# Will this change to a Trainium2 kernel pass its check?

The kernel runs 3 model parts in a row (sana, mpt1b, qwenmoe) on the 8 cores of one Trainium2 chip. It is written with Tile and Bass and kept as a source tree under src/, which a build step joins into one file. The check builds it, runs it in the instruction-level simulator with the race detector on, and compares the outputs with a reference. The source before the change passes.

## The change

~~~diff
--- a/src/mpt1b/out.py
+++ b/src/mpt1b/out.py
@@ -1,7 +1,7 @@
 from src.common import rank0
 from src.common.base import ALU, BF16, F32, P
 from src.common.stream import DESCRIPTOR
-from src.mpt1b.config import COLS, SLOTS
+from src.mpt1b.config import COLS
 from src.mpt1b.mlp import received
 def reduce(kn, s):
     acc, got = kn.psum("aux", [P, COLS], F32), received(kn, s)
@@ -11,9 +11,9 @@
     kn.nc.vector.tensor_tensor(out=y[:], in0=kn["m_x2", s][:], in1=acc[:], op=ALU.add)
 def rows(kn, s):
     return kn["g1"][:, s, 0:16, :].rearrange("p k t -> p (k t)")
-def send_rows(kn):
-    parts = [(lambda r, s=s: rows(kn, s)[:, COLS * r : COLS * (r + 1)], kn["y1", s][:]) for s in range(SLOTS)]
-    rank0.send(kn, parts, [rows(kn, s) for s in range(SLOTS)])
+def send_rows(kn, slots):
+    parts = [(lambda r, s=s: rows(kn, s)[:, COLS * r : COLS * (r + 1)], kn["y1", s][:]) for s in slots]
+    rank0.send(kn, parts, [rows(kn, s) for s in slots])
 def store(kn, s):
     kn.nc.sync.dma_start(out=kn.outs[1][s * P : (s + 1) * P, :], in_=rows(kn, s), max_dma_last_dim=DESCRIPTOR)
 
--- a/src/sana/plan.py
+++ b/src/sana/plan.py
@@ -3,8 +3,8 @@
 PLACES = {
     "sana_wk": ("r1", 0, 1), "sana_wv": ("r1", QKV, 1), "sana_wq": ("r1", 2 * QKV, 1),
     "sana_wo": ("r2", 0, 1), "sana_wup": ("r2", W, 1), "sana_wdown": ("r2", 2 * W, 1),
-    "sana_k": ("b", 0, 1), "sana_v": ("b", 2304, 1), "cols": ("b", 0, 5),
-    "sana_qt": ("b", 5120, 2), "state": ("b", 6656, 1), "key_sum": ("b", 7424, 1), "den": ("b", 7456, 2), "scaled": ("b", 7520, 1),
+    "sana_k": ("b", 0, 1), "sana_v": ("b", 2304, 1), "cols": ("kt", 8832, 5),
+    "sana_qt": ("b", 5120, 2), "state": ("b", 6656, 1), "key_sum": ("b", 7424, 1), "den": ("b", 7456, 2), "scaled": ("kt", 7680, 1),
     "xn": ("c", 0, 2), "res": ("c", 0, 1), "x3": ("c", 4480, 1),
     "rows0": ("c", 6720, 1), "rows1": ("c", 7488, 1), "rows2": ("c", 8256, 1), "rows3": ("c", 9024, 1), "rows4": ("c", 9792, 1),
     "mix3": ("a", 0, 1), "by_core": ("b", 8640, 1), "keep_last": ("b", 8672, 1), "sana_g_m": ("d", 0, 1), "sana_b_m": ("d", 576, 1), "x_own": ("kt", 0, 1), "b_o": ("kt", 2240, 1),
--- a/src/schedule.py
+++ b/src/schedule.py
@@ -81,6 +81,7 @@
     accs, ps = {0: mpt_qkv.begin(kn, 0)}, {}
     kn.stream.hold("m_begin", 0)
     kn.stream.load(mpt_loads.output(kn) + mpt_loads.up(kn))
+    kn.stream.later(mpt_loads.down(kn))
     qk = {0: mpt_qkv.finish(kn, 0, accs[0])}
     attend.slope_rows(kn)
     for s in range(3):
@@ -88,29 +89,32 @@
             accs[s + 1] = mpt_qkv.begin(kn, s + 1)
         mpt_qkv.turn_qk(kn, s, qk[s])
         ps[s] = [attend.scores(kn, s, h) for h in range(2)]
+        if s == 0:
+            oproj.project_out(kn, 3)
+            kn.stream.drip("o", 3, count=2)
+        if s == 1:
+            up.send_normal(kn, 3, up.second_norm(kn, 3))
         if s < 2:
             qk[s + 1] = mpt_qkv.finish(kn, s + 1, accs[s + 1])
             attend.send_mix(kn, s, ps[s])
-        if s == 0:
-            oproj.project_out(kn, 3)
-        if s == 1:
-            up.send_normal(kn, 3, up.second_norm(kn, 3))
+    hidden = up.up(kn, 3)
+    kn.stream.drip("up", 3)
+    attend.send_mix(kn, 2, ps[2])
     mpt_oproj.project(kn, 0)
-    attend.send_mix(kn, 2, ps[2])
-    hidden = up.up(kn, 3)
-    for s in range(1, 3):
-        mpt_oproj.project(kn, s)
+    up.send_hidden(kn, 3, hidden)
+    mpt_oproj.project(kn, 1)
+    kn.stream.drip("m_o", 1, count=2)
+    mpt_oproj.project(kn, 2)
     norms.send_normal(kn, "m_h2", 0, norms.second(kn, 0))
-    up.send_hidden(kn, 3, hidden)
+    down.down(kn, 3)
     for s in range(1, 3):
         norms.send_normal(kn, "m_h2", s, norms.second(kn, s))
+    kn.stream.drip("down", 3, count=3)
     hs = {0: mpt_mlp.up(kn, 0)}
     kn.stream.hold("m_up", 0, 0)
-    kn.stream.load(mpt_loads.down(kn))
     kn.stream.load(keys.load(kn, i) for i in range(4))
     kn.stream.load(q_loads.small(kn))
     kn.stream.load(q_loads.qkv(kn))
-    down.down(kn, 3)
     down.send_rows(kn)
     hs[1] = mpt_mlp.up(kn, 1)
     mpt_mlp.turn_hidden(kn, 0, hs[0])
@@ -136,18 +140,20 @@
     mpt_mlp.turn_hidden(kn, 2, hidden)
     q_qkv.rotate(kn)
     q_attend.new_score(kn)
-    mpt_mlp.down(kn, 2)
     q_qkv.masked(kn)
     out.reduce(kn, 1)
+    mpt_mlp.down(kn, 2)
+    out.send_rows(kn, (0, 1))
     scores = q_attend.scores(kn)
     q_attend.softmax(kn, scores)
+    q_attend.values(kn)
+    q_oproj.project(kn)
+    for s in range(2):
+        out.store(kn, s)
     out.reduce(kn, 2)
-    q_attend.values(kn)
-    out.send_rows(kn)
-    q_oproj.project(kn)
-    for s in range(3):
-        out.store(kn, s)
+    out.send_rows(kn, (2,))
     q_oproj.finish(kn)
+    out.store(kn, 2)
 def run(kn):
     with kn.tc.manual_schedule():
         head(kn)
~~~

## Review

The diff moves cols to region kt at 8832 and scaled to kt at 7680 in src/sana/plan.py, and moves the calls around them in src/schedule.py. Which entries across src place tiles in region kt, and at which offsets, and where is the region's size set?

~~~text
$ grep -rnE '"kt"' src
src/mpt1b/plan.py:7:    "m_x2": ("c", 0, 1), "y1": ("b", 9728, 3), "m_rows": ("kt", 4096, 2), "m_cols": ("kt", 5120, 5),
src/qwenmoe/plan.py:4:    "key_t": ("kt", 0, 1), "k_raw": ("a", 0, 4), "values": ("x", 0, 1), "q_ht": ("st", 2112, 1),
src/sana/plan.py:10:    "mix3": ("a", 0, 1), "by_core": ("b", 8640, 1), "keep_last": ("b", 8672, 1), "sana_g_m": ("d", 0, 1), "sana_b_m": ("d", 576, 1), "x_own": ("kt", 0, 1), "b_o": ("kt", 2240, 1),
src/memory.py:8:    "kt": 16384,
~~~

The grep lists the entries in kt: m_rows at 4096, m_cols at 5120 with 5 slots, key_t at 0, x_own at 0 and b_o at 2240, and src/memory.py line 8 gives kt 16384. From that result, how does src/memory.py place tiles in regions, and does it order one tenant of a byte range after another?

~~~text
$ cat -n src/memory.py | sed -n '1,75p'
1	from src.mpt1b.plan import PLACES as MPT1B
2	from src.qwenmoe.plan import PLACES as QWENMOE
3	from src.sana.plan import PLACES as SANA
4	REGIONS = {
5	    "g0": 20480,
6	    "g1": 20480,
7	    "x": 17920,
8	    "kt": 16384,
9	    "st": 2624,
10	    "r1": 32768,
11	    "r2": 32768,
12	    "r3": 24576,
13	    "r4": 8192,
14	    "con": 3712,
15	    "a": 8192,
16	    "b": 11264,
17	    "c": 10560,
18	    "d": 2688,
19	}
20	COMMON = {
21	    "g0": ("g0", 0, 1), "g1": ("g1", 0, 1), "x": ("x", 0, 1), "stats": ("st", 0, 1),
22	    "ident": ("con", 0, 1), "block": ("con", 256, 1), "causal": ("con", 512, 1),
23	    "vec_rows": ("con", 768, 1), "ln1_vec": ("con", 1024, 1), "ln_stats": ("con", 1184, 2),
24	    "sum16": ("con", 1440, 1), "odd16": ("con", 1472, 1), "ones": ("con", 1504, 1), "half": ("con", 1536, 1),
25	    "stat_out": ("con", 1568, 6), "mean_var": ("con", 1760, 4), "rstd": ("con", 1888, 2),
26	}
27	PLACES = COMMON | SANA | MPT1B | QWENMOE
28	BANKS = {"acc": (0, 4), "tp": (4, 2), "aux": (6, 2)}
~~~

src/memory.py merges the three plans into byte offsets per region and gives PSUM banks acc four, tp two and aux two; it shows no ordering of tenants. From the diff hunks, what is the order of calls in src/schedule.py lines 26 to 105, including the lines between the hunks?

~~~text
$ cat -n src/schedule.py | sed -n '26,105p'
26	    qkv.keys_values(kn, (0, 1), [((0, 1), xs, (("act", "dve"), ("act",)))], between)
27	    load(oproj.residual_loads(kn))
28	    load(loads.output(kn))
29	    load(up.vector_loads(kn))
30	    load(loads.up(kn))
31	    load(loads.down(kn))
32	    for prepare in (state.prepare, mix.prepare, down.prepare, keys.prepare, attend.prepare, kn.const.attention):
33	        prepare(kn)
34	    load(norms.gain_loads(kn) + attend.slope_loads(kn))
35	    qkv.keys_values(kn, (2, 3), [((2, 3), later, (("act", "dve"),))])
36	def sana(kn):
37	    drip = kn.stream.drip
38	    kn.stream.later(mpt_loads.qkv(kn))
39	    mixes = {}
40	    qkv.prepare_rows(kn)
41	    oproj.residual(kn)
42	    qs = {0: qkv.queries(kn, 0)}
43	    state.collect(kn)
44	    kn.const.sequences(kn)
45	    for s in range(1, 4):
46	        qs[s] = qkv.queries(kn, s)
47	        if s > 1:
48	            mix.send_mix(kn, s - 2, mix.turn_mix(kn, mixes[s - 2]))
49	        mixes[s - 1] = mix.mix(kn, s - 1, qkv.turn_queries(kn, qs[s - 1]))
50	    mix.send_mix(kn, 2, mix.turn_mix(kn, mixes[2]))
51	    mixes[3] = mix.mix(kn, 3, qkv.turn_queries(kn, qs[3]))
52	    oproj.project_out(kn, 0)
53	    last = mix.turn_mix(kn, mixes[3], "mix3")
54	    oproj.project_out(kn, 1)
55	    up.send_normal(kn, 0, up.second_norm(kn, 0))
56	    oproj.project_out(kn, 2)
57	    drip("o", 2)
58	    for s in range(1, 3):
59	        up.send_normal(kn, s, up.second_norm(kn, s))
60	    hs = {0: up.up(kn, 0), 1: up.up(kn, 1)}
61	    drip("up", 0)
62	    up.send_hidden(kn, 0, hs[0])
63	    hs[2] = up.up(kn, 2)
64	    drip("up", 1)
65	    up.send_hidden(kn, 1, hs[1])
66	    up.send_hidden(kn, 2, hs[2])
67	    drip("up", 2)
68	    down.down(kn, 0)
69	    down.down(kn, 1)
70	    drip("down", 0)
71	    norms.send_normal(kn, "h1", 0, norms.first(kn, 0))
72	    down.down(kn, 2)
73	    drip("down", 2)
74	    for s in range(1, 3):
75	        norms.send_normal(kn, "h1", s, norms.first(kn, s))
76	    mix.send_mix(kn, 3, last)
77	def mpt1b(kn):
78	    turn_keys = iter(zip(range(keys.CHUNKS), ("act", "dve") * 4))
79	    mpt_qkv.prepare(kn)
80	    mpt_oproj.prepare(kn)
81	    accs, ps = {0: mpt_qkv.begin(kn, 0)}, {}
82	    kn.stream.hold("m_begin", 0)
83	    kn.stream.load(mpt_loads.output(kn) + mpt_loads.up(kn))
84	    qk = {0: mpt_qkv.finish(kn, 0, accs[0])}
85	    attend.slope_rows(kn)
86	    for s in range(3):
87	        if s < 2:
88	            accs[s + 1] = mpt_qkv.begin(kn, s + 1)
89	        mpt_qkv.turn_qk(kn, s, qk[s])
90	        ps[s] = [attend.scores(kn, s, h) for h in range(2)]
91	        if s < 2:
92	            qk[s + 1] = mpt_qkv.finish(kn, s + 1, accs[s + 1])
93	            attend.send_mix(kn, s, ps[s])
94	        if s == 0:
95	            oproj.project_out(kn, 3)
96	        if s == 1:
97	            up.send_normal(kn, 3, up.second_norm(kn, 3))
98	    mpt_oproj.project(kn, 0)
99	    attend.send_mix(kn, 2, ps[2])
100	    hidden = up.up(kn, 3)
101	    for s in range(1, 3):
102	        mpt_oproj.project(kn, s)
103	    norms.send_normal(kn, "m_h2", 0, norms.second(kn, 0))
104	    up.send_hidden(kn, 3, hidden)
105	    for s in range(1, 3):
~~~

src/schedule.py shows up.send_hidden for sequence 3 after the Mpt1b projections, and a stream with hold, load, later and drip. From the three plans named in the kt result, which tiles lie in each region, with what offset and slot count, in all plan files?

~~~text
$ grep -rnE '": \("' src
src/mpt1b/plan.py:3:    "mpt1b_q": ("r3", 0, 1), "mpt1b_k": ("r3", ROWS, 1), "mpt1b_v": ("r3", 2 * ROWS, 1), "mpt1b_o": ("r4", 0, 1),
src/mpt1b/plan.py:4:    "mpt_up": ("r1", 0, 1), "mpt_down": ("r2", 0, 1),
src/mpt1b/plan.py:5:    "m_qk": ("b", 0, 2), "m_v": ("b", 2048, 1), "m_kt": ("b", 3584, 1), "m_qt": ("b", 5120, 3), "m_p": ("b", 6656, 4), "m_pt": ("b", 9728, 2),
src/mpt1b/plan.py:6:    "m_hid": ("b", 0, 2), "m_hid_t": ("b", 4096, 2), "m_part": ("r4", 0, 2),
src/mpt1b/plan.py:7:    "m_x2": ("c", 0, 1), "y1": ("b", 9728, 3), "m_rows": ("kt", 4096, 2), "m_cols": ("kt", 5120, 5),
src/mpt1b/plan.py:8:    "slope": ("con", 1952, 1), "slope_row": ("con", 1984, 1), "place": ("con", 2496, 1),
src/mpt1b/plan.py:9:    "m_max": ("con", 3264, 4), "m_sum": ("con", 3392, 4), "m_rstd": ("con", 3520, 6), "gains": ("d", 1152, 1),
src/qwenmoe/scratch.py:4:    "q": ("g1", 0, (16, 2, 128), BF16), "v": ("g1", 512, (16, 256), BF16), "masked": ("g1", 1024, (128, 2, 16, 16), BF16),
src/qwenmoe/scratch.py:5:    "pt": ("g1", 2048, (128, 4, 16), BF16), "mix": ("g1", 2176, (128, 2, 16), BF16), "diag": ("g1", 2240, (16, 2, 16), BF16),
src/qwenmoe/scratch.py:6:    "small": ("g1", 2304, (16, 6, 2), F32), "cross": ("g1", 2560, (16, 4, 128), F32),
src/qwenmoe/scratch.py:7:    "qk": ("g0", 0, (16, 4, 128), F32), "turned": ("g0", 2048, (16, 4, 128), F32),
src/qwenmoe/scratch.py:8:    "part": ("g0", 0, (16, 2048), BF16), "rows": ("g1", 0, (16, 2048), BF16),
src/qwenmoe/plan.py:3:    "qwenmoe_q": ("r3", 0, 1), "qwenmoe_k": ("r3", ROWS, 1), "qwenmoe_v": ("r3", 2 * ROWS, 1), "q_wo": ("r1", 0, 1),
src/qwenmoe/plan.py:4:    "key_t": ("kt", 0, 1), "k_raw": ("a", 0, 4), "values": ("x", 0, 1), "q_ht": ("st", 2112, 1),
src/qwenmoe/plan.py:5:    "q_rows": ("c", 6720, 1), "q_cols": ("c", 7744, 1), "q_bias": ("b", 8192, 1), "q_cos": ("d", 0, 1), "q_sin": ("d", 256, 1), "q_p": ("con", 1984, 1), "sum_tmp": ("con", 768, 1), "eye16": ("con", 768, 1),
src/sana/plan.py:4:    "sana_wk": ("r1", 0, 1), "sana_wv": ("r1", QKV, 1), "sana_wq": ("r1", 2 * QKV, 1),
src/sana/plan.py:5:    "sana_wo": ("r2", 0, 1), "sana_wup": ("r2", W, 1), "sana_wdown": ("r2", 2 * W, 1),
src/sana/plan.py:6:    "sana_k": ("b", 0, 1), "sana_v": ("b", 2304, 1), "cols": ("b", 0, 5),
src/sana/plan.py:7:    "sana_qt": ("b", 5120, 2), "state": ("b", 6656, 1), "key_sum": ("b", 7424, 1), "den": ("b", 7456, 2), "scaled": ("b", 7520, 1),
src/sana/plan.py:8:    "xn": ("c", 0, 2), "res": ("c", 0, 1), "x3": ("c", 4480, 1),
src/sana/plan.py:9:    "rows0": ("c", 6720, 1), "rows1": ("c", 7488, 1), "rows2": ("c", 8256, 1), "rows3": ("c", 9024, 1), "rows4": ("c", 9792, 1),
src/sana/plan.py:10:    "mix3": ("a", 0, 1), "by_core": ("b", 8640, 1), "keep_last": ("b", 8672, 1), "sana_g_m": ("d", 0, 1), "sana_b_m": ("d", 576, 1), "x_own": ("kt", 0, 1), "b_o": ("kt", 2240, 1),
src/memory.py:21:    "g0": ("g0", 0, 1), "g1": ("g1", 0, 1), "x": ("x", 0, 1), "stats": ("st", 0, 1),
src/memory.py:22:    "ident": ("con", 0, 1), "block": ("con", 256, 1), "causal": ("con", 512, 1),
src/memory.py:23:    "vec_rows": ("con", 768, 1), "ln1_vec": ("con", 1024, 1), "ln_stats": ("con", 1184, 2),
src/memory.py:24:    "sum16": ("con", 1440, 1), "odd16": ("con", 1472, 1), "ones": ("con", 1504, 1), "half": ("con", 1536, 1),
src/memory.py:25:    "stat_out": ("con", 1568, 6), "mean_var": ("con", 1760, 4), "rstd": ("con", 1888, 2),
~~~

The same diff hunks use kn.stream.later, drip, hold and load, which the schedule lines also show. Which lines of src define and use these functions, and with which names and counts do other callers hold or drip?

~~~text
$ grep -rnE 'def (later|drip|hold|load|tile|place|psum|send|expect)\b|drip\(|\.hold\(|\.later\(|"cols"|"scaled"' src
src/qwenmoe/keys.py:8:def load(kn, i):
src/sana/mix.py:23:def turn_mix(kn, rows, name="cols"):
src/sana/plan.py:6:    "sana_k": ("b", 0, 1), "sana_v": ("b", 2304, 1), "cols": ("b", 0, 5),
src/sana/plan.py:7:    "sana_qt": ("b", 5120, 2), "state": ("b", 6656, 1), "key_sum": ("b", 7424, 1), "den": ("b", 7456, 2), "scaled": ("b", 7520, 1),
src/sana/up.py:18:    part, h = kn.tile("scaled", [P, COLS], F32), kn["rows"].next()
src/sana/up.py:23:    send(kn, ("h2", s), kn["g1"][:, s], turn(kn, h, "cols", 3, "act", ways=2), tail=TAIL, spread=16)
src/sana/up.py:30:    send(kn, ("hid", s), kn["g0"][:, s], turn(kn, h[:, 0:COLS], "cols", 4, "dve", ways=4), spread=HID_P // 8)
src/sana/ln1.py:7:def load(kn, s):
src/schedule.py:38:    kn.stream.later(mpt_loads.qkv(kn))
src/schedule.py:57:    drip("o", 2)
src/schedule.py:61:    drip("up", 0)
src/schedule.py:64:    drip("up", 1)
src/schedule.py:67:    drip("up", 2)
src/schedule.py:70:    drip("down", 0)
src/schedule.py:73:    drip("down", 2)
src/schedule.py:82:    kn.stream.hold("m_begin", 0)
src/schedule.py:108:    kn.stream.hold("m_up", 0, 0)
src/common/rank0.py:8:def send(kn, parts, buffers):
src/common/arena.py:12:    def tile(self, name, shape, dtype, part=None, at=0):
src/common/arena.py:19:    def psum(self, tag, shape, dtype):
src/common/stream.py:13:    def load(self, pieces, queue=None):
src/common/stream.py:25:    def hold(self, *event):
src/common/stream.py:27:    def later(self, pieces):
src/common/stream.py:29:    def drip(self, *event, count=1):
src/common/stream.py:32:            self.hold(*event)
src/common/order.py:3:def hold(kn, engine, event, reason):
src/common/columns.py:6:def send(kn, key, dst, cols, tail=0, spread=0):
src/common/exchange.py:17:    def send(self, key, dst, src, pattern, sizes=None, spread="repeat"):
src/build.py:158:def load(name):
src/build.py:181:    def place(name):
~~~

The greps list the tile placements and show later and drip in src/common/stream.py lines 27 to 32; scaled and cols are used in src/sana/up.py lines 18 to 30. From the drip calls in the diff, what do hold, later and drip wait on, and on which queue?

~~~text
$ cat -n src/common/stream.py | sed -n '1,45p'
1	from src.common.base import BF16, P
2	from src.common.order import hold
3	RING = 12
4	DESCRIPTOR = 1024
5	def cut(src):
6	    run = 2 * src.shape[-1]
7	    return {"max_dma_last_dim": DESCRIPTOR} if run > DESCRIPTOR and run % DESCRIPTOR == 0 else {}
8	class Stream:
9	    def __init__(self, kn):
10	        self.kn, self.tc, self.nc, self.turn = kn, kn.tc, kn.nc, 0
11	        self.waiting = []
12	        self.ring = [kn.tc.alloc_semaphore(f"stream{i}") for i in range(RING)]
13	    def load(self, pieces, queue=None):
14	        queue = queue or self.nc.sync
15	        pieces = list(pieces)
16	        for at in range(0, len(pieces), RING):
17	            group = pieces[at : at + RING]
18	            sems = [self.ring[(self.turn + i) % RING] for i in range(len(group))]
19	            self.turn += len(group)
20	            done = {(sem, 16 * len(loads)): [tile] for sem, (tile, loads) in zip(sems, group)}
21	            with self.tc.tile_critical(done=done):
22	                for sem, (_, loads) in zip(sems, group):
23	                    for dst, src in loads:
24	                        queue.dma_start(out=dst, in_=src, **cut(src)).then_inc(sem, 16)
25	    def hold(self, *event):
26	        hold(self.kn, self.nc.sync, self.kn[("event", *event)], "loads keep clear of the exchange")
27	    def later(self, pieces):
28	        self.waiting += pieces
29	    def drip(self, *event, count=1):
30	        now, self.waiting = self.waiting[:count], self.waiting[count:]
31	        if now:
32	            self.hold(*event)
33	            self.load(now)
34	class Weights:
35	    def __init__(self, kn, name, cuts, columns):
36	        self.cuts, self.tiles = list(zip(cuts, cuts[1:])), []
37	        for i, (a, b) in enumerate(self.cuts):
38	            self.tiles.append(kn.arena.tile(name, [P, b - a, columns], BF16, part=i, at=a * columns * 2))
39	        kn.kept[name] = self
40	    def __getitem__(self, k):
41	        return next(t[:, k - a, :] for (a, b), t in zip(self.cuts, self.tiles) if a <= k < b)
42	    def pieces(self, loads):
43	        return [(t, list(loads(a, b, t))) for (a, b), t in zip(self.cuts, self.tiles)]
44	def piece(tile, *loads):
45	    return tile, list(loads)
~~~

Those greps also showed src/sana/up.py as the file that takes the tile scaled at line 18 and turns into cols at lines 23 and 30. What is the size of scaled, and which engines and rows tiles do second_norm, up and send_hidden use?

~~~text
$ cat -n src/sana/up.py | sed -n '1,45p'
1	from src.common import norm
2	from src.common.base import ACTF, ALU, BF16, F32, P
3	from src.common.columns import send, turn
4	from src.common.rows import spread_own
5	from src.common.split import TAIL
6	from src.sana.config import COLS, EPS, HID_P
7	from src.sana.project import project
8	def vector_loads(kn):
9	    out = []
10	    for key in ("g_m", "b_m"):
11	        t = kn.keep(f"sana_{key}", [P, COLS], BF16)
12	        out.append((t, spread_own(kn, t, kn.ins[f"sana_{key}"])))
13	    return out
14	def second_norm(kn, s):
15	    dve, x2 = kn.nc.vector, kn["res", s][:]
16	    mv, r = norm.gathered(kn, ("x2", s)), kn.tile("rstd", [P, 1], F32)
17	    norm.rstd(kn, r[:], mv[:, 1:2], EPS)
18	    part, h = kn.tile("scaled", [P, COLS], F32), kn["rows"].next()
19	    dve.scalar_tensor_tensor(out=part[:], in0=x2, scalar=mv[:, 0:1], in1=kn["sana_g_m"][:], op0=ALU.subtract, op1=ALU.mult)
20	    dve.scalar_tensor_tensor(out=h[:, 0:COLS], in0=part[:], scalar=r[:], in1=kn["sana_b_m"][:], op0=ALU.mult, op1=ALU.add)
21	    return h
22	def send_normal(kn, s, h):
23	    send(kn, ("h2", s), kn["g1"][:, s], turn(kn, h, "cols", 3, "act", ways=2), tail=TAIL, spread=16)
24	def up(kn, s):
25	    acc = project(kn, "up", kn["g1"], kn["sana_wup"], s, [P] * 16 + [96, 97])
26	    h = kn["rows"].next()
27	    kn.nc.scalar.activation(out=h[:, 0:COLS], in_=acc[:], func=ACTF.Gelu_apprx_tanh)
28	    return h
29	def send_hidden(kn, s, h):
30	    send(kn, ("hid", s), kn["g0"][:, s], turn(kn, h[:, 0:COLS], "cols", 4, "dve", ways=4), spread=HID_P // 8)
~~~

Stream shows Weights calling kn.arena.tile when built, later only appending pieces, and drip holding the SP queue on an event before loading. From that arena call, what does src/common/arena.py check, and does it order tenants?

~~~text
$ cat -n src/common/arena.py | sed -n '1,60p'
1	import concourse.bass as bass
2	from src.common.base import width
3	BANK = 2048
4	class Arena:
5	    def __init__(self, tc, stack, regions, places, banks):
6	        self.start, at = {}, 0
7	        for name, size in regions.items():
8	            self.start[name], at = (at, size), at + size
9	        self.places, self.banks = places, banks
10	        self.sbuf = stack.enter_context(tc.sbuf_pool(name="arena", bufs=1))
11	        self.bank = stack.enter_context(tc.tile_pool(name="banks", bufs=1, space=bass.MemoryType.PSUM))
12	    def tile(self, name, shape, dtype, part=None, at=0):
13	        region, offset, bufs = self.places[name]
14	        start, size = self.start[region]
15	        slot = -(-width(shape, dtype) // 32) * 32
16	        assert offset + at + bufs * slot <= size, f"{name}: {offset + at} + {bufs} x {slot} bytes in {region} of {size}"
17	        tag = name if part is None else f"{name}_{part}"
18	        return self.sbuf.tile(shape, dtype, name=tag, tag=tag, bufs=bufs, offset=start + offset + at)
19	    def psum(self, tag, shape, dtype):
20	        first, bufs = self.banks[tag]
21	        assert width(shape, dtype) <= BANK, f"{tag}: {shape} is more than a bank"
22	        return self.bank.tile(shape, dtype, name=tag, tag=tag, bufs=bufs, offset=first * BANK)
~~~

The diff adds kn.stream.later(mpt_loads.down(kn)) and the drips of 2, 1, 2 and 3 pieces. Which lines of src/mpt1b set the cuts and columns of the Weights objects, the width ROWS, and the events that hold waits on?

~~~text
$ grep -rnE 'Weights\(|\.pieces\(|^(QKV|W|ROWS|COLS|HID_P|DIM|SLOTS|CUTS|[A-Z_]*CUTS?[A-Z_]*)\b.* = |^[A-Z_, ]+ = .*[0-9]|"event"' src
src/mpt1b/config.py:1:D = 2048
src/mpt1b/config.py:2:KT = 16
src/mpt1b/config.py:3:HEADS, E = 2, 128
src/mpt1b/config.py:4:COLS = HEADS * E
src/mpt1b/config.py:5:UP = 1024
src/mpt1b/config.py:6:SLOTS = 3
src/mpt1b/config.py:7:EPS = 1e-5
src/mpt1b/config.py:8:SCALE = 0.088388348
src/mpt1b/mlp.py:5:HALF = 512
src/mpt1b/mlp.py:11:        kn.kept["event", "m_up", s, i] = accumulate(kn, lhs, [(a[:], [w[k][:, i * HALF : (i + 1) * HALF] for k in range(KT)])])
src/mpt1b/plan.py:1:ROWS = 16 * 256 * 2
src/mpt1b/loads.py:7:    return Weights(kn, f"{layer}_{name}", cuts, COLS).pieces(lambda a, b, t: [(t[:], w[:, a:b, :])])
src/mpt1b/loads.py:12:    return Weights(kn, "mpt1b_o", (0, 8, KT), COLS).pieces(lambda a, b, t: [(t[:], src[:, a:b, :])])
src/mpt1b/loads.py:15:    return Weights(kn, "mpt_up", range(0, KT + 1, step), UP).pieces(lambda a, b, t: [(t[:], w[:, a:b, :])])
src/mpt1b/loads.py:18:    return Weights(kn, "mpt_down", range(UP // P + 1), D).pieces(lambda a, b, t: [(t[:], src[:, a:b, :])])
src/mpt1b/attend.py:5:ROWS = 33
src/mpt1b/qkv.py:10:    kn.kept["event", "m_begin", s] = multiply(kn, s, accs, range(KT // 2))
src/mpt1b/qkv.py:17:    kn.kept["event", "m_qkv", s] = multiply(kn, s, accs, range(KT // 2, KT))
src/mpt1b/oproj.py:11:    kn.kept["event", "m_o", s] = accumulate(kn, [kn["g0"][:, s, k, :] for k in range(KT)], [(acc[:], [w[k] for k in range(KT)])])
src/main.py:10:SETS = 45
src/qwenmoe/norm.py:5:ROWS = 32
src/qwenmoe/config.py:1:D = 2048
src/qwenmoe/config.py:2:KT = 16
src/qwenmoe/config.py:3:SEQS = 16
src/qwenmoe/config.py:4:HEADS, E = 2, 128
src/qwenmoe/config.py:5:COLS = HEADS * E
src/qwenmoe/config.py:6:PAST = 256
src/qwenmoe/config.py:8:EPS = 1e-6
src/qwenmoe/config.py:9:SCALE = 0.088388348
src/qwenmoe/config.py:10:TOKENS = slice(1, 32, 2)
src/qwenmoe/scratch.py:2:SIZE = {F32: 4, BF16: 2}
src/qwenmoe/plan.py:1:ROWS = 16 * 256 * 2
src/qwenmoe/loads.py:11:    return Weights(kn, "q_wo", (0, 1, 2), D).pieces(lambda a, b, t: [(t[:], src[:, a:b, :])])
src/qwenmoe/oproj.py:7:CHUNK = 512
src/qwenmoe/keys.py:4:STEP, CHUNKS = 8, 8
src/sana/config.py:2:D = 2240
src/sana/config.py:3:SLOTS = (128, 256, 384, 0)
src/sana/config.py:4:KT = 18
src/sana/config.py:5:HEADS, E = 9, 32
src/sana/config.py:7:COLS = 280
(74 lines in all)
~~~

The arena checks an SBUF tile against its region's end and a PSUM tile against the bank's size, and holds no code that orders tenants; src/mpt1b/loads.py line 18 cuts mpt_down into eight pieces. From the attend calls that the diff reorders around project_out(3) and second_norm(3), which tiles, PSUM tags and engines do scores and send_mix use?

~~~text
$ cat -n src/mpt1b/attend.py | sed -n '1,55p'
1	from src.common import softmax, transpose
2	from src.common.base import BF16, F32, P
3	from src.common.columns import send
4	from src.mpt1b.config import HEADS, SLOTS
5	ROWS = 33
6	def slope_loads(kn):
7	    slope = kn.keep("slope", [ROWS, HEADS], BF16)
8	    kn.nc.gpsimd.memset(slope[:], 0.0)
9	    return [(slope, [(slope[p : p + 1, :], kn.ins["mpt1b_slope"][:].unsqueeze(0)) for p in (0, 32)])]
10	def prepare(kn):
11	    place = kn.keep("place", [ROWS, SLOTS, P], BF16)
12	    kn.nc.gpsimd.memset(place[:], 0.0)
13	    for p, pattern in ((0, [[0, SLOTS], [1, P]]), (32, [[P, SLOTS], [0, P]])):
14	        kn.nc.gpsimd.iota(place[p : p + 1, :, :], pattern=pattern, base=0, channel_multiplier=0, allow_small_or_imprecise_dtypes=True)
15	def slope_rows(kn):
16	    row = kn.keep("slope_row", [ROWS, HEADS, P], BF16)
17	    kn.nc.vector.tensor_copy(out=row[:], in_=kn["slope"][:].unsqueeze(2).to_broadcast([ROWS, HEADS, P]))
18	def scores(kn, s, h):
19	    nc, n = kn.nc, (s + 1) * P
20	    sc = kn.psum("aux", [P, n], F32)
21	    nc.tensor.matmul(sc[:], lhsT=kn["m_qt", s][:, h, :], rhs=kn["m_kt"][:, h, 0:n], start=True, stop=False)
22	    nc.tensor.matmul(sc[:], lhsT=kn["slope_row"][:, h, :], rhs=kn["place"][:].rearrange("p a b -> p (a b)")[:, 0:n], start=False, stop=False)
23	    nc.tensor.matmul(sc[:, n - P : n], lhsT=kn.const.ident[:], rhs=kn.const.causal[:], start=False, stop=True)
24	    p = kn.tile("m_p", [P, n], BF16)
25	    softmax.rows(kn, p[:], sc[:])
26	    return p
27	def values(kn, s, h, p, out):
28	    ps = transpose.blocks(kn, p, s + 1)
29	    pt = kn.tile("m_pt", [P, s + 1, P], BF16)
30	    kn.evac.copy(pt[:], ps[:], ("act", "dve")[h])
31	    for r in range(s + 1):
32	        v = kn["m_v"][:, r, h * P : (h + 1) * P]
33	        kn.nc.tensor.matmul(out, lhsT=v, rhs=pt[:, r, :], start=r == 0, stop=r == s)
34	def send_mix(kn, s, ps):
35	    acc = kn.psum("acc", [P, HEADS, P], F32)
36	    for h, p in enumerate(ps):
37	        values(kn, s, h, p, acc[:, h, :])
38	    mix = kn.tile("m_cols", [P, HEADS, P], BF16)
39	    kn.evac.copy(mix[:], acc[:], "act")
40	    send(kn, ("m_mix", s), kn["g0"][:, s], mix)
~~~

The lines show m_cols slots of 512 bytes, so five end at 7680, while scores use aux and send_mix uses acc. From kn.psum there and received in the diff: how many acc banks does mpt_qkv.begin hold across project_out(3), and where do received(2) and Qwen's received lie in g0?

~~~text
$ grep -rnE 'psum\(|received\(|accs = |, kn\["g[01]"\]|return kn\["g[01]"\]|SIZE\[' src
src/mpt1b/mlp.py:7:    halves = [kn.psum("acc", [P, HALF], F32) for _ in range(2)]
src/mpt1b/mlp.py:25:        acc = kn.psum("acc", [P, HALF], F32)
src/mpt1b/mlp.py:28:    got = received(kn, s)
src/mpt1b/mlp.py:31:def received(kn, s):
src/mpt1b/mlp.py:32:    return kn["g0"][:, s, 0:16, :].rearrange("p (r c) t -> p r (c t)", c=2)
src/mpt1b/attend.py:20:    sc = kn.psum("aux", [P, n], F32)
src/mpt1b/attend.py:35:    acc = kn.psum("acc", [P, HEADS, P], F32)
src/mpt1b/attend.py:40:    send(kn, ("m_mix", s), kn["g0"][:, s], mix)
src/mpt1b/qkv.py:9:    accs = [kn.psum("acc", [P, COLS], F32) for _ in range(3)]
src/mpt1b/out.py:7:    acc, got = kn.psum("aux", [P, COLS], F32), received(kn, s)
src/mpt1b/out.py:13:    return kn["g1"][:, s, 0:16, :].rearrange("p k t -> p (k t)")
src/mpt1b/norms.py:16:    send(kn, (key, s), kn["g1"][:, s], turn(kn, h, "m_cols", 2, "act", ways=2), spread=16)
src/mpt1b/oproj.py:9:    acc = kn.psum("acc", [P, COLS], F32)
src/qwenmoe/scratch.py:18:    at //= SIZE[dtype]
src/qwenmoe/attend.py:10:    sc, qm = kn.psum("aux", [SEQS, HEADS, PAST], F32), scratch.view(kn, "masked")
src/qwenmoe/attend.py:34:    pe, ps = kn.nc.tensor, kn.psum("tp", [P, 2 * HEADS, SEQS], BF16)
src/qwenmoe/attend.py:40:    acc, cache = kn.psum("aux", [P, HEADS, SEQS], F32), kn["values"]
src/qwenmoe/qkv.py:6:    accs = [kn.psum("acc", [SEQS, COLS], F32) for _ in range(3)]
src/qwenmoe/qkv.py:24:    ps = kn.psum("tp", [P, HEADS, SEQS], BF16)
src/qwenmoe/oproj.py:11:        acc = kn.psum("acc", [SEQS, CHUNK], F32)
src/qwenmoe/oproj.py:14:    got = received(kn)
src/qwenmoe/oproj.py:16:def received(kn):
src/qwenmoe/oproj.py:17:    return kn["g0"][:, 0, 0:16, :].rearrange("p k t -> p (k t)")
src/qwenmoe/oproj.py:19:    got, x, y = received(kn), rows(kn, 0), scratch.view(kn, "rows")
src/qwenmoe/oproj.py:21:        acc, at = kn.psum("acc", [SEQS, CHUNK], F32), slice(c, c + CHUNK)
src/qwenmoe/keys.py:13:    raw, ps = kn["k_raw", i], kn.psum("tp", [P, STEP, P], BF16)
src/sana/down.py:9:    acc = project(kn, "down", kn["g0"], kn["sana_wdown"], s, [HID_P] * (HID_KT - 1) + [HID_P + 1])
src/sana/mix.py:8:    ps = kn.psum("aux", [P, HW + 16], F32)
src/sana/mix.py:26:    send(kn, ("mix", s), kn["g0"][:, s], cols, spread=16)
src/sana/project.py:5:    acc = kn.psum("acc", [P, COLS], F32)
src/sana/state.py:8:    ps = kn.psum("aux", [P, 3, 132], F32)
src/sana/up.py:23:    send(kn, ("h2", s), kn["g1"][:, s], turn(kn, h, "cols", 3, "act", ways=2), tail=TAIL, spread=16)
src/sana/up.py:25:    acc = project(kn, "up", kn["g1"], kn["sana_wup"], s, [P] * 16 + [96, 97])
src/sana/up.py:30:    send(kn, ("hid", s), kn["g0"][:, s], turn(kn, h[:, 0:COLS], "cols", 4, "dve", ways=4), spread=HID_P // 8)
src/sana/qkv.py:19:    accs = [[kn.psum("acc", [P, HW], F32) for _ in range(2)] for _ in slots]
src/sana/qkv.py:33:    pq, ks = kn.psum("acc", [P, HW], F32), range(KT)
src/sana/ln1.py:28:    nc, vec, dst = kn.nc, kn["ln1_vec"], kn["g1"]
src/sana/ln1.py:29:    ps = kn.psum("tp", [P, len(chunk), len(slots), P], BF16)
src/sana/oproj.py:18:    acc = project(kn, "o", kn["g0"], kn["sana_wo"], s, [P] * KT)
src/common/transpose.py:4:    ps = kn.psum("tp", [width, n, rows], BF16)
(42 lines in all)
~~~

begin holds three acc banks of four, project_out(3) takes one, received(2) is g0 slot 2 and Qwen's is slot 0; those lines do not show the scratch slot. From rank0.send split in the diff: which semaphores and sets does each send take, and what are the qkv cuts and scratch slot?

~~~text
$ grep -rnE 'SETS|\.sets|semaphore|wait_ge|then_inc|rank0\.send\(|kn\[[a-z]+\]|cuts = |for .*cuts|layer.*cuts|critical\(|self\.free|\.pop\(' src
src/mpt1b/loads.py:5:def spread(kn, layer, name, cuts=(0, 8, KT)):
src/mpt1b/loads.py:7:    return Weights(kn, f"{layer}_{name}", cuts, COLS).pieces(lambda a, b, t: [(t[:], w[:, a:b, :])])
src/mpt1b/out.py:16:    rank0.send(kn, parts, [rows(kn, s) for s in range(SLOTS)])
src/main.py:10:SETS = 45
src/main.py:27:        kn.ex = Exchange(kn, stack, SETS, [kn[t][:] for t in ("g0", "g1", "stats", "q_ht", ("x", 0), ("x", 1), ("x", 2), ("x", 3))])
src/qwenmoe/scratch.py:12:    flat = kn[buf][0 : shape[0], 3, :, :].rearrange("p k t -> p (k t)")
src/qwenmoe/qkv.py:16:    cos, sin = (kn[n][:].rearrange("p a b -> p (a b)").unsqueeze(1).to_broadcast(heads) for n in ("q_cos", "q_sin"))
src/qwenmoe/oproj.py:15:    rank0.send(kn, [(lambda r: got[SEQS * r : SEQS * (r + 1), :], part)], [got])
src/sana/down.py:20:    rank0.send(kn, parts, [kn["x", s][:] for s in range(4)])
src/common/rank0.py:10:    landed = ex.free.pop(0)
src/common/stream.py:12:        self.ring = [kn.tc.alloc_semaphore(f"stream{i}") for i in range(RING)]
src/common/stream.py:21:            with self.tc.tile_critical(done=done):
src/common/stream.py:24:                        queue.dma_start(out=dst, in_=src, **cut(src)).then_inc(sem, 16)
src/common/stream.py:37:        for i, (a, b) in enumerate(self.cuts):
src/common/stream.py:41:        return next(t[:, k - a, :] for (a, b), t in zip(self.cuts, self.tiles) if a <= k < b)
src/common/stream.py:43:        return [(t, list(loads(a, b, t))) for (a, b), t in zip(self.cuts, self.tiles)]
src/common/exchange.py:7:        self.free, self.ring = list(self.cc.sems[DEPTH + 1 :]), deque(self.cc.sems[:DEPTH])
src/common/exchange.py:9:        self.sets, self.leaving = {}, deque()
src/common/exchange.py:13:        one = self.sets[key] = {"landed": self.free.pop(0), "left": self.ring[0], "due": 0, "sources": []}
src/common/exchange.py:18:        one = self.sets.get(key) or self.open(key)
src/common/exchange.py:24:        self.cc.wait_inc(self.sets[key]["landed"], self.sets[key]["due"], acquire=buffers)
src/build.py:27:        n = todo.pop()
~~~

The grep shows scratch in slot 3 at src/qwenmoe/scratch.py line 12, qkv cuts (0, 8, KT), and rank0.send popping one entry of ex.free from a pool sized by SETS = 45; it does not show how many entries remain. The pool size, key_t's lifetime and the release rule in Tile stay open. Does the changed kernel pass the check?

## Verdict

1. The change moves cols and scaled from b to kt, runs sequence 3 of Sana earlier, drips mpt_down and splits send_rows.
2. In b, scaled (7520 to 8640) met m_p (6656 to 9728). second_norm(3) now precedes send_mix(1), which still reads m_p; sharing would make a cycle. In kt, scaled takes 7680 to 8800. m_cols has slots of 2 x 128 x 2 = 512 bytes, so five from 5120 end at 7680. cols starts at 8832. No overlap among these; key_t also starts at kt 0, and its lifetime was not read.
3. begin holds three of four acc banks; project_out(3) takes the fourth, and finish(s + 1) follows. This closes the bank hazard.
4. mpt_down has eight pieces, and the drips take 2 + 1 + 2 + 3 = 8, if earlier drips emptied the list. Piece 4 likely touches sana_wdown, so SP likely waits for down(3). send_hidden(3) precedes that drip, and the old source also loaded mpt_down before down(3). Likely no cycle, but Tile's release rule was not read.
5. received(2) is g0 slot 2, Qwen's received is slot 0 and scratch is slot 3, so the late reduce(2) shares none of them.
6. Each rank0.send pops ex.free; one more send needs a spare entry among SETS = 45. The count was not read, so this is the open risk that weighs most; it likely has room.

Forecast: passes.

## The check

~~~text
tile_stack_sana_mpt1b_qwenmoe.py: 49 modules, 1260 lines
Relative error of output 0 in the simulator: 2.700e-03
Relative error of output 1 in the simulator: 4.009e-03
Relative error of output 2 in the simulator: 4.916e-03
1 passed
~~~

## What the pass rests on

The result answers that the changed kernel passes, with three outputs close to the reference. From the transposes of m_p in send_mix: which engine reads m_p?

~~~text
$ grep -rnE 'def |nc\.|blocks\(|evac' src/common/transpose.py
2:def blocks(kn, src, n, rows=P, ways=1):
10:        kn.nc.tensor.transpose(out=ps[:, c, :], in_=col, identity=kn.const.ident[0:rows, 0:rows])
~~~

The answer is that nc.tensor transposes in src/common/transpose.py line 10, so m_p is read on PE through blocks in values. Those lines did not show the turn of send_normal. From src/sana/up.py line 3: does turn in src/common/columns.py use the same PE transposes?

~~~text
$ cat -n src/common/columns.py | sed -n '1,40p'
1	from src.common import transpose
2	from src.common.base import BF16, P
3	MAIN = "R p c t -> S p (R c) t"
4	SPREAD = "R (q k) c t -> S (R q) (k c) t"
5	TAIL = "R (p a) t -> S (R p) a t"
6	def send(kn, key, dst, cols, tail=0, spread=0):
7	    blocks = cols.shape[1] - (1 if tail else 0)
8	    if spread:
9	        n = blocks * cols.shape[0]
10	        done = [dst[0 : 8 * spread, 0 : n // spread, :]]
11	        kn.ex.send(key, done[0], cols[:, 0:blocks, :], SPREAD, sizes={"q": spread})
12	    else:
13	        done = [dst[:, 0:16, :]]
14	        kn.ex.send(key, done[0], cols[:, 0:blocks, :], MAIN)
15	    if tail:
16	        done.append(dst[0 : 4 * tail, 16:18, :])
17	        kn.ex.send(key, done[1], cols[0:tail, blocks, :], TAIL, sizes={"a": 2})
18	    kn.ex.arrived(key, done)
19	def turn(kn, rows, name, n, engine=None, ways=1):
20	    ps = transpose.blocks(kn, rows, n, ways=ways)
21	    out = kn.tile(name, list(ps.shape), BF16)
22	    kn.evac.copy(out[:], ps[:], engine)
23	    return out
~~~

The answer is yes: turn in src/common/columns.py line 20 calls transpose.blocks, so the row of second_norm and the later m_p are both transposed on PE. This patch returns scaled alone to b at 7520, where m_p lives, and leaves cols in kt. Does the build still find an order?

The move of scaled to kt 7680 keeps second_norm(3) clear of m_p. Back at b 7520, its 1120 bytes meet the m_p slots of sequence 1, which send_mix(1) reads later. The vector write of scaled should wait for the PE transposes of m_p; on PE these stand behind the transposes of send_normal(3), which need the row computed from scaled. The three waits close a cycle, so Tile's scheduler should report a deadlock at the build.

~~~diff
--- a/src/sana/plan.py
+++ b/src/sana/plan.py
@@ -4,7 +4,7 @@
     "sana_wk": ("r1", 0, 1), "sana_wv": ("r1", QKV, 1), "sana_wq": ("r1", 2 * QKV, 1),
     "sana_wo": ("r2", 0, 1), "sana_wup": ("r2", W, 1), "sana_wdown": ("r2", 2 * W, 1),
     "sana_k": ("b", 0, 1), "sana_v": ("b", 2304, 1), "cols": ("kt", 8832, 5),
-    "sana_qt": ("b", 5120, 2), "state": ("b", 6656, 1), "key_sum": ("b", 7424, 1), "den": ("b", 7456, 2), "scaled": ("kt", 7680, 1),
+    "sana_qt": ("b", 5120, 2), "state": ("b", 6656, 1), "key_sum": ("b", 7424, 1), "den": ("b", 7456, 2), "scaled": ("b", 7520, 1),
     "xn": ("c", 0, 2), "res": ("c", 0, 1), "x3": ("c", 4480, 1),
     "rows0": ("c", 6720, 1), "rows1": ("c", 7488, 1), "rows2": ("c", 8256, 1), "rows3": ("c", 9024, 1), "rows4": ("c", 9792, 1),
     "mix3": ("a", 0, 1), "by_core": ("b", 8640, 1), "keep_last": ("b", 8672, 1), "sana_g_m": ("d", 0, 1), "sana_b_m": ("d", 576, 1), "x_own": ("kt", 0, 1), "b_o": ("kt", 2240, 1),
~~~

Deadlock at the build: Tile's scheduler likely stops with the slot of scaled waiting for the release of m_p, PE standing at the transposes of send_normal(3), and no simulator run.

~~~text
tile_stack_sana_mpt1b_qwenmoe.py: 49 modules, 1260 lines
E   concourse.bass_interp.DeadlockException: Deadlock detected!
E   Tile scaled_1554 (needed by I-1555, InstTensorScalarPtr from src/sana/up.py:19) is waiting for a slot of tag 'scaled' (without tag= or offset=, a tile's tag is its name) of pool 'arena' (bufs=1); live tiles on the bytes of that tag's free slots: m_p_1529, m_p_1541.
E   If tiles on the same bytes must be live at the same time, give one of them other bytes, for example with offset= or a larger ring window.
Core 0 deadlocked waiting for tile slot scaled_1554 (space=SB, bytes=143360, tag=Some("scaled_arena_95")) in I-1555
(cores stuck: [0]; every core's waits and its program are in check.log)
1 failed
~~~

## Why

In src/schedule.py the change puts second_norm(3) ahead of attend.send_mix(1), whose PE transposes have yet to read m_p. On PE they follow the transposes of send_normal(3), which need the row computed from scaled; a wait of scaled for m_p would close a cycle. src/sana/plan.py moves scaled from b at 7520, inside the range of m_p, to kt at 7680, and the check passed. With scaled alone returned to b, Tile's scheduler deadlocked at the build: scaled, needed by src/sana/up.py line 19, waited for a slot while two m_p tiles were live on its bytes. The message does not print PE's place; the cols move, mpt_down drips and send_rows split were not isolated. With second_norm(3) after send_mix(1), scaled and m_p passed on shared bytes; with it ahead, separate bytes passed and shared bytes deadlocked.

Read before the verdict: src/memory.py:1-75, src/schedule.py:26-105, src/common/stream.py:1-45, src/sana/up.py:1-45, src/common/arena.py:1-60, src/mpt1b/attend.py:1-55.
